# Will this change to a Trainium2 kernel pass its check?

The kernel runs 3 model parts in a row (ast, sdxl, stablelm) on the 8 cores of one Trainium2 chip. It is written with Tile and Bass and kept as a source tree under src/, which a build step joins into one file. The check builds it, runs it in the instruction-level simulator with the race detector on, and compares the outputs with a reference. The source before the change passes.

## The change

~~~diff
--- a/src/ast/attention.py
+++ b/src/ast/attention.py
@@ -20,6 +20,7 @@
             here = slice(at, at + size)
             ahead.added(at, size, s.do("dve", env.nc.vector.tensor_copy, x[:, here], env.tile("a.xin")[:, here]))
         ahead.end()
+        heads.prepare(s)
 def gather(env, i):
     Gathered(env, f"a{i}.1", cfg.COLS, cfg.GATHER_WAVES).send()
 def attend(env, i, cols):
--- a/src/ast/layer.py
+++ b/src/ast/layer.py
@@ -1,5 +1,5 @@
 from src.ast import attention, config as cfg, mlp, weights
-from src.common import consts, heads, publish
+from src.common import consts, publish
 def loads(env):
     parts = (("wqkv", weights.qkv), ("wof", weights.out), ("wup", weights.up), ("wdown", weights.down))
     return [(f"a{i}.{name}", lambda i=i, make=make: make(env, i)) for i in range(cfg.LAYERS) for name, make in parts]
@@ -23,5 +23,4 @@
     consts.load(env)
     cols.load_first()
     attention.first(env, cols)
-    heads.prepare(env)
 
--- a/src/common/heads.py
+++ b/src/common/heads.py
@@ -14,12 +14,12 @@
         Buffer("v", [PART, TOKENS // PART, SLOTS, PART], BF16, first, last),
         *(Buffer(f"vt{i}", [PART, TOKENS], BF16, first, last) for i in (0, 1)),
     ]
-def prepare(env):
-    memset = env.nc.vector.memset
-    memset(env.tile("k")[HEAD:], 0.0)
-    memset(env.tile("k")[HEAD : HEAD + 1], 1.0)
-    memset(env.tile("v")[:, :, :, HEAD:], 1.0)
-    memset(env.tile("q")[HEAD:], 0.0)
+def prepare(s):
+    tile, memset = s.env.tile, s.env.nc.vector.memset
+    zero = s.do("dve", memset, tile("k")[HEAD:], 0.0)
+    s.do("dve", memset, tile("k")[HEAD : HEAD + 1], 1.0, needs=(zero,))
+    s.do("dve", memset, tile("q")[HEAD:], 0.0)
+    s.do("dve", memset, tile("v")[:, :, :, HEAD:], 1.0)
 def clear_maxima(env):
     env.nc.vector.memset(env.tile("q")[HEAD : HEAD + 1], 0.0)
 class PairSplit:
--- a/src/schedule.py
+++ b/src/schedule.py
@@ -1,6 +1,6 @@
 STAGES = (
     ["setup", "a0.norm", "a.vectors", "a0.qkv", "a0.attn", "s.vectors", "l.vectors", "a0.out", "a0.mnorm", "a0.up", "a0.down", "s.columns", "a0.sum"]
-    + ["a1.norm", "s.memory", "a1.qkv", "a1.attn", "a1.out", "a1.mnorm", "a1.up", "a1.down", "l.tables", "a1.sum"]
+    + ["a1.norm", "s.memory", "a1.qkv", "a1.attn", "a1.out", "a1.mnorm", "a1.up", "a1.down", "l.tables", "s.heads", "a1.sum"]
     + ["s.norm", "s.qkv", "s.attn", "s.out", "a.publish", "s.cross", "s.cout", "s.mnorm", "s.up", "s.down", "s.sum"]
     + ["l.norm", "s.publish", "l.qkv", "l.attn", "l.out", "l.end"]
 )
--- a/src/sdxl/config.py
+++ b/src/sdxl/config.py
@@ -12,7 +12,8 @@
 EPS = "eps5"
 PAIR, ALL = ("core_a", "core_b"), ("core_a", "core_b", "hbm")
 SHARDING = {
-    **{f"sdxl_w_{n}": (None, PAIR) for n in ("q", "k", "v", "ck", "cv")},
+    **{f"sdxl_w_{n}": (None, PAIR) for n in ("q", "k", "v")},
+    **{f"sdxl_w_{n}": (None, ALL) for n in ("ck", "cv")},
     "sdxl_w_gate": (None, ALL),
     "sdxl_b_gate": (ALL,),
     "sdxl_w_up": (None, ALL),
--- a/src/sdxl/cross.py
+++ b/src/sdxl/cross.py
@@ -5,15 +5,12 @@
 from src.common.heads import HIGH, LOW, SCALE
 from src.common.softmax import exponential, negated_max
 from src.sdxl import config as cfg, mlp
-from src.sdxl.memory import place
 PAIRS = cfg.WIDTH // PART
 PER = 5
 def key(env, head):
-    core, slot = place(head)
-    return env.tile("s.cks")[:, core, slot, :]
+    return env.tile("s.ck")[:, head % 2, head // 2, :]
 def value(env, head):
-    core, slot = place(head)
-    return env.tile("s.cvs")[:, core, slot, :]
+    return env.tile("s.cv")[:, head, :]
 def follow(env, cols):
     columns = env.tile("s.ch")
     return Follow(env, env.tile("s.x")[:], env.tile("s.cn")[:], "work1", cfg.EPS, lambda k: columns[:, k, :], cfg.COLS // 2, lambda k: cols.col("g_c", k), lambda k: cols.col("b_c", k))
--- a/src/sdxl/layer.py
+++ b/src/sdxl/layer.py
@@ -14,6 +14,7 @@
         "s.vectors": lambda: cols.load(),
         "s.columns": lambda: cols.turn(),
         "s.memory": lambda: memory.make(env),
+        "s.heads": lambda: memory.spread(env),
         "s.norm": lambda: (attention.gather(env), enter(env, env.tile("y0"))),
         "s.qkv": lambda: attention.attend(env),
         "s.attn": lambda: attention.send(env),
--- a/src/sdxl/memory.py
+++ b/src/sdxl/memory.py
@@ -1,30 +1,30 @@
-from src.common.heads import HIGH, LOW
 from src.common.matmul import accumulate
-from src.common.project import weights_first
-from src.common.shapes import BF16, F32, HEAD, PART
+from src.common.shapes import BF16, CORES, F32, HEAD, PART
 from src.sdxl import config as cfg
+EACH = cfg.WIDTH // CORES
 def make(env):
-    nc, raw, mem, weight = env.nc, env.tile("s.memr"), env.tile("s.mem"), env.tile("s.wckv")
+    nc, raw, mem, weight, mine = env.nc, env.tile("s.memr"), env.tile("s.mem"), env.tile("s.wckv"), env.tile("s.kv")
     for first in range(0, cfg.MEM_COLS, 8):
         turned = env.arena.psum("one", [PART, 8, PART], BF16)
         for j in range(8):
             nc.tensor.transpose(turned[:, j, :], raw[:, (first + j) * PART : (first + j + 1) * PART], env.tile("ident")[:])
         nc.vector.tensor_copy(mem[:, first : first + 8, :], turned[:])
-    k, v = env.tile("s.ck"), env.tile("s.cv")
+    out = env.arena.psum("one", [PART, 512], F32)
+    accumulate(env, out[:, : 2 * EACH], [(mem[:, j, :], weight[:, j, :]) for j in range(cfg.MEM_COLS)])
+    nc.vector.tensor_copy(mine[:], out[:, : 2 * EACH])
+    flat = "p r c -> p (r c)"
+    keys, values = (env.tile(name)[:].rearrange(flat).rearrange("p (r c) -> p r c", r=CORES) for name in ("s.keys", "s.values"))
+    env.exchange.gather([(keys, mine[:, :EACH]), (values, mine[:, EACH:])])
+def spread(env):
+    nc, keys, values, k, v = env.nc, env.tile("s.keys"), env.tile("s.values"), env.tile("s.ck"), env.tile("s.cv")
     nc.vector.memset(k[HEAD : HEAD + 1], 1.0)
     nc.vector.memset(v[:, :, HEAD:], 1.0)
-    for cols, places in ((slice(0, PART), ((LOW, 0), (HIGH, 1))), (slice(PART, cfg.MINE), ((LOW, 2),))):
-        out = weights_first(env, weight, cols, cfg.MEM_COLS, lambda k, _: mem[:, k, :], 1, cfg.MEM)
-        for rows, slot in places:
-            nc.vector.tensor_copy(k[:HEAD, slot, :], out.piece(0, rows))
-    out = env.arena.psum("one", [PART, 512], F32)
-    vals = slice(cfg.MINE, 2 * cfg.MINE)
-    accumulate(env, out[:, : cfg.MINE], [(mem[:, j, :], weight[:, j, vals]) for j in range(cfg.MEM_COLS)])
-    nc.vector.tensor_copy(v[:, :, :HEAD], out[:, : cfg.MINE].rearrange("p (n e) -> p n e", e=HEAD))
-    flat = "p n e -> p (n e)", "p r n e -> p r (n e)"
-    keys, vals = env.tile("s.cks"), env.tile("s.cvs")
-    env.exchange.gather([(keys[:].rearrange(flat[1]), k[:].rearrange(flat[0])), (vals[:].rearrange(flat[1]), v[:].rearrange(flat[0]))])
-def place(head):
-    pair, i = divmod(head, 5)
-    return (2 * pair, i) if i < 3 else (2 * pair + 1, i - 3)
+    flat = keys[:].rearrange("p r c -> p (r c)")
+    for first in range(0, cfg.COLS, 5):
+        turned = env.arena.psum("one", [PART, 8, PART], BF16)
+        for j in range(5):
+            nc.tensor.transpose(turned[:, j, :], flat[:, (first + j) * PART : (first + j + 1) * PART], env.tile("ident")[:])
+        nc.vector.tensor_copy(k[:HEAD, 0, first : first + 5, :], turned[:HEAD, :5, :])
+        nc.vector.tensor_copy(k[:HEAD, 1, first : first + 5, :], turned[HEAD:, :5, :])
+    nc.vector.tensor_copy(v[:, :, :HEAD], values[:].rearrange("p r c -> p (r c)").rearrange("p (n e) -> p n e", e=HEAD))
 
--- a/src/sdxl/plan.py
+++ b/src/sdxl/plan.py
@@ -5,16 +5,17 @@
 from src.sdxl import config as cfg
 COLUMNS = 6 * cfg.COLS + 2 * cfg.HIDDEN
 WAVES = (4, 3, 2, 1)
-SLOTS = cfg.WHOLE + 1
 def memory():
+    each = cfg.WIDTH // CORES
     return [
-        Buffer("s.wckv", [PART, cfg.MEM_COLS, 2 * cfg.MINE], BF16, "a0.up", "s.memory"),
+        Buffer("s.wckv", [PART, cfg.MEM_COLS, 2 * each], BF16, "a0.up", "s.memory"),
         Buffer("s.memr", [PART, cfg.MEM_COLS * PART], BF16, "a0.up", "s.memory"),
         Buffer("s.mem", [PART, cfg.MEM_COLS, PART], BF16, "s.memory", "s.memory"),
-        Buffer("s.ck", [HEAD + 1, SLOTS, cfg.MEM], BF16, "s.memory", "a1.qkv"),
-        Buffer("s.cv", [PART, SLOTS, HEAD + 1], BF16, "s.memory", "a1.qkv"),
-        Buffer("s.cks", [HEAD + 1, CORES, SLOTS, cfg.MEM], BF16, "s.memory", "s.cross"),
-        Buffer("s.cvs", [PART, CORES, SLOTS, HEAD + 1], BF16, "s.memory", "s.cross"),
+        Buffer("s.kv", [PART, 2 * each], BF16, "s.memory", "a1.qkv"),
+        Buffer("s.keys", [PART, CORES, each], BF16, "a0.up", "s.heads"),
+        Buffer("s.values", [PART, CORES, each], BF16, "a0.up", "s.heads"),
+        Buffer("s.ck", [HEAD + 1, 2, cfg.COLS, cfg.MEM], BF16, "s.heads", "s.cross"),
+        Buffer("s.cv", [PART, 2 * cfg.COLS, HEAD + 1], BF16, "s.heads", "s.cross"),
     ]
 def cross():
     pairs = cfg.WIDTH // PART
--- a/src/sdxl/weights.py
+++ b/src/sdxl/weights.py
@@ -1,6 +1,6 @@
 from src.common.columns import Columns
 from src.common.heads import PairSplit
-from src.common.shapes import HEAD, PART
+from src.common.shapes import CORES, HEAD, PART
 from src.sdxl import config as cfg
 from src.sdxl.plan import COLUMNS
 BY_BLOCK = "(k p) c -> p k c"
@@ -15,8 +15,9 @@
     tile = env.tile("s.wqkv")
     return two(env, tile, "k", 0, 256) + two(env, tile, "q", 128, 320) + two(env, tile, "v", 384, 512)
 def cross_memory(env):
-    tile = env.tile("s.wckv")
-    return [(env.tile("s.memr")[:], env.ins["sdxl_mem"][:, :])] + two(env, tile, "ck", 0, 128) + two(env, tile, "cv", 192, 320)
+    tile, each = env.tile("s.wckv"), cfg.WIDTH // CORES
+    halves = [(tile[:, :, i * each : (i + 1) * each], env.ins[f"sdxl_w_{n}"].rearrange(BY_BLOCK, p=PART)) for i, n in enumerate(("ck", "cv"))]
+    return [(env.tile("s.memr")[:], env.ins["sdxl_mem"][:, :]), *halves]
 def out(env):
     size = cfg.WHOLE * HEAD
     view = env.ins["sdxl_w_o"].rearrange("(j r) c -> r j c", r=2 * size + HEAD)
--- a/src/stablelm/attention.py
+++ b/src/stablelm/attention.py
@@ -25,7 +25,7 @@
         s.warm(banks.flat(0), cfg.WARM)
         work = Projection(s, banks, cols, Gathered(env, "l", cfg.COLS, cfg.GATHER_WAVES))
         heads = Heads(s, banks, work.ready, outs)
-        work.run([lambda i=i: heads.scores(i) for i in range(cfg.HEADS)])
+        work.run([lambda i=i: heads.scores(i) for i in (0, 1)])
         heads.run()
 def send(env):
     env.exchange.gather([(env.tile(f"l.mall{j}")[:], env.tile(f"l.m{j}")[:]) for j in range(BLOCKS)])
--- a/src/stablelm/causal.py
+++ b/src/stablelm/causal.py
@@ -66,14 +66,14 @@
     def run(self):
         n = len(self.outs)
         self.turn(0)
-        self.turn(1)
         for i in range(n):
             self.weigh(i)
             if i + 2 < n:
-                self.turn(i + 2)
+                self.scores(i + 2)
+            if i + 1 < n:
+                self.turn(i + 1)
             if i:
-                self.sum(i - 1)
                 self.divide(i - 1)
-        self.sum(n - 1)
+            self.sum(i)
         self.divide(n - 1)
 
--- a/src/stablelm/plan.py
+++ b/src/stablelm/plan.py
@@ -18,8 +18,8 @@
         Buffer("l.mask", [PART, 2, PART], BF16, "l.tables", "l.qkv"),
         Buffer("l.odd.raw", [SHARD, WINDOW + PART], F32, "l.vectors", "l.tables"),
         Buffer("l.odd", [SHARD, WINDOW + PART], BF16, "l.tables", "l.out"),
-        Buffer("l.cos", [PART, cfg.TOKENS], F32, "l.tables", "l.qkv"),
-        Buffer("l.sin", [PART, cfg.TOKENS], F32, "l.tables", "l.qkv"),
+        Buffer("l.cos", [PART, cfg.TOKENS], BF16, "l.tables", "l.qkv"),
+        Buffer("l.sin", [PART, cfg.TOKENS], BF16, "l.tables", "l.qkv"),
     ]
 def buffers():
     return [
@@ -31,7 +31,7 @@
         Buffer("l.wqkv", [PART, cfg.COLS, 3 * cfg.MINE], BF16, "s.up", "l.qkv"),
         Buffer("l.wo", [PART, cfg.COLS, cfg.MINE], BF16, "s.up", "l.out"),
         *(Buffer(f"l.flat{i}", [PART, cfg.TOKENS], BF16, "l.qkv", "l.qkv") for i in range(4)),
-        *(Buffer(f"l.{n}{i}", [PART, cfg.TOKENS], F32, "l.qkv", "l.qkv") for i in range(4) for n in ("straight", "crossed")),
+        *(Buffer(f"l.{n}{i}", [PART, cfg.TOKENS], BF16, "l.qkv", "l.qkv") for i in range(4) for n in ("straight", "crossed")),
         Buffer("l.qbias", [PART, 2], F32, "l.tables", "l.qkv"),
         *(Buffer(f"l.m{i}", [PART, cfg.TOKENS], BF16, "l.qkv", "l.out") for i in range(cfg.MINE // PART)),
         *(Buffer(f"l.mall{i}", [PART, CORES, cfg.TOKENS], BF16, "l.attn", "l.out") for i in range(cfg.MINE // PART)),
--- a/src/stablelm/project.py
+++ b/src/stablelm/project.py
@@ -15,7 +15,7 @@
         for part in most:
             for bank in range(len(ORDER)):
                 self.product(bank, part, part is most[0], False)
-        later = {4: [scores[0]], 5: [scores[1]], 6: scores[2:]}
+        later = {4: [scores[0]], 5: [scores[1]], 6: []}
         for bank, (kind, j) in enumerate(ORDER):
             made = self.product(bank, final, False, True)
             follow = self.values(j, bank, made) if kind == "v" else self.rotate(kind, j, bank, made)
@@ -35,16 +35,16 @@
         bias, scale = (self.cols.col("b_k", j), 1.0) if kind == "k" else (env.tile("l.qbias")[:, j : j + 1], SCALE)
         out = s.do("act", nc.scalar.activation, flat[:], self.banks.flat(bank)[:, :n], ACT.Identity, bias=bias, scale=scale, needs=(made,))
         self.banks.release(bank, 1, out)
-        along = s.do("pool", nc.gpsimd.tensor_tensor, out=straight[:], in0=flat[:], in1=env.tile("l.cos")[:], op=ALU.mult, needs=(out,))
+        along = s.do("dve", nc.vector.tensor_tensor, out=straight[:], in0=flat[:], in1=env.tile("l.cos")[:], op=ALU.mult, needs=(out,))
         def follow():
             other = 6 + bank % 2
             swapped = s.matmul(self.banks.flat(other)[:, :n], env.tile("l.rotate")[:], flat[:], needs=(out, *self.banks.needs(other)), mark=True)
             cross = s.do("dve", nc.vector.tensor_tensor, out=crossed[:], in0=self.banks.flat(other)[:, :n], in1=env.tile("l.sin")[:], op=ALU.mult, needs=(swapped,))
             self.banks.release(other, 1, cross)
-            for i, (engine, queue) in enumerate((("dve", nc.vector), ("pool", nc.gpsimd))):
+            for i in (0, 1):
                 rows, slot = slice(i * HEAD, (i + 1) * HEAD), 2 * j + i
-                token = s.do(engine, queue.tensor_tensor, out=env.tile(kind)[:HEAD, slot, :n], in0=straight[rows, :], in1=crossed[rows, :], op=ALU.add, needs=(along, cross))
-                self.ready[kind, slot] = token
+                dst = env.tile(kind)[:HEAD, slot, :n]
+                self.ready[kind, slot] = s.do("dve", nc.vector.tensor_tensor, out=dst, in0=straight[rows, :], in1=crossed[rows, :], op=ALU.add, needs=(along, cross))
         return follow
     def values(self, j, bank, made):
         s, env, nc, n = self.s, self.env, self.env.nc, cfg.TOKENS
~~~

## Review

The diff reorders turn, scores, weigh, sum and divide in run() of src/stablelm/causal.py and stops handing scores[2:] to the projection in src/stablelm/project.py. From that hunk: which waits, bank releases and marks do scores, turn, weigh, sum and divide use, and can the new issue order on an engine make one of them wait on a later instruction?

~~~text
$ cat -n src/stablelm/causal.py | sed -n '1,80p'
1	from src.common.shapes import ACT, ALU, AXIS, HEAD, PART
2	from src.stablelm import config as cfg
3	from src.stablelm.plan import ROWS
4	N = cfg.TOKENS
5	LATE = 256
6	class Heads:
7	    def __init__(self, s, banks, ready, outs):
8	        self.s, self.env, self.banks, self.ready, self.outs = s, s.env, banks, ready, outs
9	        self.mask, self.ident = s.env.tile("l.mask"), s.env.tile("ident")
10	        self.least, self.row, self.weighed, self.summed, self.mixed = {}, {}, {}, {}, {}
11	    def work(self, name, i):
12	        return self.env.tile(f"{name}{i % 2}")
13	    def masked(self, out, lhs, rhs, at, kind, needs):
14	        size = out.shape[0]
15	        self.s.matmul(out, lhs, rhs, True, False, needs)
16	        return self.s.matmul(out[:, at : at + size], self.ident[:size, :size], self.mask[:size, kind, :size], False, True, mark=True)
17	    def score(self, i, b):
18	        s, (at, size), bank = self.s, ROWS[b], b % 2
19	        out = self.banks.flat(bank)[:size, : at + size]
20	        q, k = self.env.tile("q")[:, i, at : at + size], self.env.tile("k")[:, i, : at + size]
21	        made = self.masked(out, q, k, at, 0, (self.ready["q", i], self.ready["k", i], *self.banks.needs(bank)))
22	        neg = self.least_of(i, b)[:size]
23	        self.least[i] = s.do("dve", self.env.nc.vector.tensor_reduce, out=neg, in_=out, axis=AXIS.X, op=ALU.max, negate=True, needs=(made,))
24	        self.banks.release(bank, 1, self.least[i])
25	    def least_of(self, i, b):
26	        column = i % 2 * len(ROWS) + b
27	        return self.env.tile(f"neg{i // 2}")[:, column : column + 1]
28	    def turn(self, i):
29	        s, bank = self.s, 6 + i % 2
30	        row, needs = self.banks.flat(bank)[:1, :N], (self.least[i], *self.banks.needs(bank))
31	        for b, (at, size) in enumerate(ROWS):
32	            turned = s.matmul(row[:, at : at + size], self.least_of(i, b)[:size], self.ident[:size, :size], needs=needs, mark=b == len(ROWS) - 1)
33	        self.row[i] = s.do("dve", self.env.nc.vector.tensor_copy, self.env.tile("q")[HEAD : HEAD + 1, i, :N], row, needs=(turned,))
34	        self.banks.release(bank, 1, self.row[i])
35	    def place(self, i, b):
36	        first = 2 + i % 2 * 2
37	        return (first, 0) if b == 0 else (first + 1, (b - 1) * LATE)
38	    def weigh(self, i):
39	        s, weights, outs, made = self.s, self.work("weights", i), [], []
40	        for b, (at, size) in enumerate(ROWS):
41	            bank, column = self.place(i, b)
42	            outs.append(self.banks.flat(bank)[:size, column : column + N - at])
43	            needs = (self.row[i], *(self.banks.needs(bank) if column == 0 else ()))
44	            made.append(self.masked(outs[b], self.env.tile("k")[:, i, at : at + size], self.env.tile("q")[:, i, at:N], 0, 1, needs))
45	        for b, (at, size) in enumerate(ROWS):
46	            needs = (made[0] if b == 0 else made[-1], self.summed.get(i - 2))
47	            token = s.do("act", self.env.nc.scalar.activation, weights[:size, b, at:N], outs[b], ACT.Exp, needs=needs)
48	            self.weighed[i, b] = token
49	        for b in range(len(ROWS)):
50	            self.banks.release(self.place(i, b)[0], 1, token)
51	    def sum(self, i):
52	        s, weights, bank = self.s, self.work("weights", i), 6 + i % 2
53	        for b, (at, size) in enumerate(ROWS):
54	            needs = (self.weighed[i, b], self.ready["v", i // 2], *(self.banks.needs(bank) if b == 0 else ()))
55	            last = b == len(ROWS) - 1
56	            self.summed[i] = s.matmul(self.banks.flat(bank)[:, at:N], self.env.tile("v")[:size, b, i, :], weights[:size, b, at:N], b == 0, last, needs, last)
57	    def divide(self, i):
58	        s, nc, rinv, sums = self.s, self.env.nc, self.work("rinv", i)[:, :N], self.banks.flat(6 + i % 2)
59	        log = s.do("act", nc.scalar.activation, rinv, sums[HEAD:, :N], ACT.Ln, needs=(self.summed[i], self.mixed.get(i - 2)))
60	        inverse = s.do("act", nc.scalar.activation, rinv, rinv, ACT.Exp, scale=-1.0, needs=(log,))
61	        self.mixed[i] = s.do("dve", nc.vector.tensor_tensor, out=self.outs[i], in0=sums[:HEAD, :N], in1=rinv, op=ALU.mult, needs=(inverse,))
62	        self.banks.release(6 + i % 2, 1, self.mixed[i], inverse)
63	    def scores(self, i):
64	        for b in range(len(ROWS)):
65	            self.score(i, b)
66	    def run(self):
67	        n = len(self.outs)
68	        self.turn(0)
69	        self.turn(1)
70	        for i in range(n):
71	            self.weigh(i)
72	            if i + 2 < n:
73	                self.turn(i + 2)
74	            if i:
75	                self.sum(i - 1)
76	                self.divide(i - 1)
77	        self.sum(n - 1)
78	        self.divide(n - 1)
~~~

The lines showed turn(i) and sum(i) both on bank 6 + i % 2, and divide(i) as its reader. The new order issues sum(0), then turn(2), then divide(0), all on bank 6. Other hazards: late scores on banks 0 and 1, heads.prepare in s, s.keys and s.ck placement, gather layout, BF16 tables. The call banks.needs leads to the bank code, likely src/common/banks.py: does needs name a reader not yet issued?

~~~text
$ cat -n src/common/banks.py | sed -n '1,40p'
1	from src.common.shapes import F32, PART
2	TILES = ((0, 2), (2, 2), (4, 2), (6, 2))
3	COLUMNS = 512
4	class Banks:
5	    def __init__(self, env):
6	        self.tiles = [(first, count, env.arena.banks(first, [PART, count, COLUMNS], F32)) for first, count in TILES]
7	        self.free = [()] * 8
8	    def view(self, bank, count=1):
9	        for first, n, tile in self.tiles:
10	            if first <= bank and bank + count <= first + n:
11	                return tile[:, bank - first : bank - first + count, :]
12	        raise AssertionError((bank, count))
13	    def flat(self, bank):
14	        return self.view(bank)[:, 0, :]
15	    def needs(self, bank, count=1):
16	        return [token for i in range(bank, bank + count) for token in self.free[i]]
17	    def release(self, bank, count, *tokens):
18	        for i in range(bank, bank + count):
19	            self.free[i] = tokens
~~~

Lines 15 to 19 of src/common/banks.py answer no: needs returns the tokens last passed to release, so turn(2) gets the tokens row[0] left, not a reader of sum(0) that is issued later. The next question, from the calls to s.do, s.matmul and heads.prepare(s) in the diff: where are do, matmul and the class of s defined, and which blocks does each open?

~~~text
$ grep -rnE 'def (do|matmul|warm|mark|finish|end|__exit__|__enter__|contract|gather|prepare|wait|emit)\(|Streams?\(|tile_critical|class .*(Stream|Script|Arena|Exchange)' src
src/main.py:39:        env.exchange, env.stream = Exchange(env), Stream(env)
src/sdxl/mlp.py:14:def gather(env):
src/sdxl/attention.py:15:def gather(env):
src/common/section.py:20:    def __enter__(self):
src/common/section.py:22:        self.body = self.env.tc.tile_critical(name=self.name, done=self.done)
src/common/section.py:25:    def __exit__(self, *error):
src/common/section.py:44:    def mark(self, engine, instruction):
src/common/section.py:51:    def do(self, engine, call, *args, needs=(), **kwargs):
src/common/section.py:57:    def matmul(self, out, lhs, rhs, start=True, stop=True, needs=(), mark=False):
src/common/section.py:67:    def warm(self, out, count, needs=()):
src/common/arena.py:28:class Arena:
src/common/stream.py:2:class Stream:
src/common/stream.py:14:        with self.env.tc.tile_critical(name="load_" + name, done={(arrived, 16 * len(loads)): [t[:] for t in tiles.values()]}):
src/common/exchange.py:5:class Exchange:
src/common/exchange.py:18:    def gather(self, pairs):
src/common/follow.py:15:    def end(self):
src/common/follow.py:46:    def end(self):
src/common/heads.py:17:def prepare(env):
src/ast/mlp.py:15:def gather(env, i):
src/ast/attention.py:23:def gather(env, i):
src/stablelm/attention.py:14:def gather(env):
src/stablelm/attention.py:48:def end(env):
~~~

The grep placed do at line 51 and matmul at line 57 of src/common/section.py, in a section that opens a tile_critical at line 22. The question: are instructions emitted in call order, and how do needs become semaphore waits, so that the order of turn(2), the row copy and divide(0) on the PE, DVE and ACT queues can be told?

~~~text
$ cat -n src/common/section.py | sed -n '1,75p'
1	ENGINES = ("pe", "act", "dve", "pool")
2	class Token:
3	    def __init__(self, engine, value):
4	        self.engine, self.value = engine, value
5	class Semaphores:
6	    def __init__(self, env, sets=2):
7	        self.sets = [{e: env.tc.alloc_semaphore(f"section{i}_{e}") for e in ENGINES} for i in range(sets)]
8	        self.turn = 0
9	    def take(self):
10	        self.turn += 1
11	        return self.sets[self.turn % len(self.sets)]
12	class Section:
13	    def __init__(self, env, name):
14	        self.env, self.name, self.sems = env, name, env.semaphores.take()
15	        nc = env.nc
16	        self.queues = {"pe": nc.tensor, "act": nc.scalar, "dve": nc.vector, "pool": nc.gpsimd}
17	        self.count, self.seen, self.tiles = dict.fromkeys(ENGINES, 0), {}, {}
18	        self.last = {e: {} for e in ENGINES}
19	        self.open = {e: set() for e in ENGINES}
20	    def __enter__(self):
21	        self.done = {}
22	        self.body = self.env.tc.tile_critical(name=self.name, done=self.done)
23	        self.body.__enter__()
24	        return self
25	    def __exit__(self, *error):
26	        assert error[0] or not any(self.open.values()), f"{self.name}: the last matmul does not count"
27	        for engine in ENGINES:
28	            for name, value in self.last[engine].items():
29	                self.done.setdefault((self.sems[engine], value), []).append(self.tiles[name][:])
30	            if self.count[engine]:
31	                self.done.setdefault((self.sems[engine], self.count[engine]), [])
32	        return self.body.__exit__(*error)
33	    def need(self, engine, *tokens):
34	        for token in tokens:
35	            if token is not None and self.seen.get((engine, token.engine), 0) < token.value:
36	                self.queues[engine].wait_ge(self.sems[token.engine], token.value)
37	                self.seen[engine, token.engine] = token.value
38	    def touch(self, engine, aps):
39	        for ap in aps:
40	            name = getattr(getattr(ap, "tensor", None), "name", None)
41	            if name in self.env.arena.by_tensor:
42	                self.tiles[name] = self.env.arena.by_tensor[name]
43	                self.open[engine].add(name)
44	    def mark(self, engine, instruction):
45	        instruction.then_inc(self.sems[engine], 1)
46	        self.count[engine] += 1
47	        for name in self.open[engine]:
48	            self.last[engine][name] = self.count[engine]
49	        self.open[engine].clear()
50	        return Token(engine, self.count[engine])
51	    def do(self, engine, call, *args, needs=(), **kwargs):
52	        if engine == "pool" and self.count[engine]:
53	            needs = (*needs, Token(engine, self.count[engine]))
54	        self.need(engine, *needs)
55	        self.touch(engine, (*args, *kwargs.values()))
56	        return self.mark(engine, call(*args, **kwargs))
57	    def matmul(self, out, lhs, rhs, start=True, stop=True, needs=(), mark=False):
58	        self.need("pe", *needs)
59	        self.touch("pe", (out, lhs, rhs))
60	        instruction = self.env.nc.tensor.matmul(out, lhsT=lhs, rhs=rhs, start=start, stop=stop)
61	        return self.mark("pe", instruction) if mark else None
62	    def accumulate(self, out, pairs, needs=(), start=True, stop=True, mark=True):
63	        last, token = len(pairs) - 1, None
64	        for i, (lhs, rhs) in enumerate(pairs):
65	            token = self.matmul(out, lhs, rhs, start and i == 0, stop and i == last, needs if i == 0 else (), mark and i == last)
66	        return token
67	    def warm(self, out, count, needs=()):
68	        zeros = self.env.tile("zeros")
69	        for i in range(count):
70	            self.matmul(out, zeros[:, : out.shape[0]], zeros[:, : out.shape[1]], needs=needs, mark=i == count - 1)
~~~

Lines 51 to 61 of src/common/section.py answer: calls are emitted at once in call order, and on PE, DVE and ACT a section's waits come from the needs passed in; on pool, do adds the last pool token. So the copy of row[2], waiting on turn(2), precedes the product of divide(0) on DVE. Next, from the diff's heads.prepare(s) and from n = len(self.outs): is heads imported in src/ast/attention.py, does src/ast/layer.py use it otherwise, and how many outs does src/stablelm/attention.py pass?

~~~text
$ grep -rnE '\bheads\.|import .*\bheads\b|outs = |^HEADS =|^TOKENS =|^MINE =|^ROWS =|\bHeads\(|\bcausal\b|^ORDER|^WHOLE =|^WIDTH|^WIDTH, |^COLS|^MEM|^HEAD,|^HEAD =|^PART' src
src/main.py:6:from src.common import consts, heads, mlp, units
src/main.py:28:        *heads.buffers(FIRST, LAST),
src/sdxl/config.py:2:WIDTH = 1280
src/sdxl/config.py:4:COLS = WIDTH // PART
src/sdxl/config.py:5:MEM = 128
src/sdxl/config.py:6:MEM_COLS = 2048 // PART
src/sdxl/config.py:7:WHOLE = 2
src/sdxl/config.py:8:MINE = (WHOLE + 1) * HEAD
src/sdxl/attention.py:1:from src.common import heads, products, qkv, rows
src/sdxl/attention.py:19:    outs = [env.tile(f"s.mu{u}") for u in range(len(UNIT_SLOTS))]
src/sdxl/attention.py:43:    outs = [env.tile(f"s.mu{u}") for u in range(len(UNIT_SLOTS))]
src/sdxl/attention.py:48:    heads.clear_maxima(env)
src/common/rows.py:9:        outs = [banks.flat(i)[:SHARD, :size] for i, (_, size) in enumerate(cuts)]
src/common/env.py:5:        self.tc, self.nc, self.ins, self.outs = tc, tc.nc, ins, outs
src/common/shapes.py:3:PART = 128
src/common/shapes.py:4:TOKENS = 768
src/common/shapes.py:6:HEAD = 64
src/ast/config.py:3:WIDTH = 768
src/ast/config.py:4:COLS = WIDTH // PART
src/ast/config.py:5:WHOLE = 1
src/ast/layer.py:2:from src.common import consts, heads, publish
src/ast/layer.py:26:    heads.prepare(env)
src/ast/attention.py:2:from src.common import heads, products, qkv, rows
src/ast/attention.py:27:    outs = [env.tile(f"a{i}.mu{u}") for u in range(3)]
src/ast/attention.py:47:    outs = [env.tile(f"a{i}.mu{u}") for u in range(3)]
src/ast/attention.py:51:    heads.clear_maxima(env)
src/stablelm/config.py:2:WIDTH = 2048
src/stablelm/config.py:3:COLS = WIDTH // PART
src/stablelm/config.py:4:TOKENS = 320
src/stablelm/config.py:6:HEADS = 32 // CORES
src/stablelm/config.py:7:MINE = HEADS * HEAD
src/stablelm/causal.py:8:        self.s, self.env, self.banks, self.ready, self.outs = s, s.env, banks, ready, outs
src/stablelm/project.py:8:ORDER = (("k", 0), ("q", 0), ("k", 1), ("q", 1), ("v", 0), ("v", 1))
src/stablelm/plan.py:6:ROWS = blocks(cfg.TOKENS, PART)
src/stablelm/attention.py:7:from src.stablelm.causal import Heads
src/stablelm/attention.py:22:    outs = [mixed[i // 2][i % 2 * HEAD : (i % 2 + 1) * HEAD, :] for i in range(cfg.HEADS)]
src/stablelm/attention.py:27:        heads = Heads(s, banks, work.ready, outs)
src/stablelm/attention.py:28:        work.run([lambda i=i: heads.scores(i) for i in range(cfg.HEADS)])
src/stablelm/attention.py:29:        heads.run()
~~~

The grep answers: src/ast/attention.py imports heads at line 2, src/ast/layer.py used it at line 26, which the diff removes, and HEADS is 32 over CORES, with one out each. From turn(2) writing row 0 of bank 6 and divide(0) reading the rows from HEAD on ACT without a wait between them, the question is: where does the library decide which accesses to one PSUM bank conflict, and by which partitions?

~~~text
$ grep -rnE 'race[_ ]detect|detect_race|class .*Race|RaceCondition|zero_region|bank.*conflict' lib/concourse
(library or docs, not printed)
~~~

The grep shows that race_detector.pyi under lib/concourse declares a separate exception for PSUM bank conflicts at line 44 and the detector class at line 112. The question from there: does the detector object when PE writes row 0 of a bank while ACT or DVE reads other rows of that bank with nothing ordering the two?

~~~text
$ cat -n lib/concourse/race_detector.pyi | sed -n '38,117p'
(library or docs, not printed)
~~~

Line 45 of race_detector.pyi says such accesses clash inside one quadrant of 32 partitions: row 0 is in another quadrant than the rows from 64 that Ln reads. Whether one engine's order counts was not shown. Next hazard: from the diff's gather of (keys, mine) in src/sdxl/memory.py, does gather in src/common/exchange.py accept those shapes, and what order of cores does it write?

~~~text
$ cat -n src/common/exchange.py | sed -n '1,60p'
1	from concourse import mybir
2	from concourse.libnrt import CoreAddress, get_dma_mask_from_physical, logical_to_physical_core_id
3	from src.common.shapes import CORES
4	EVERYONE = [list(range(CORES))]
5	class Exchange:
6	    def __init__(self, env):
7	        self.env, self.last, self.sent = env, None, 0
8	    def send(self, waves, kind, pattern, settle=False):
9	        tc = self.env.tc
10	        targets = [dst for wave in waves for dst, _ in wave]
11	        with tc.collective(replica_groups=EVERYONE, shared_outs=targets, sems=len(waves)) as group:
12	            for i, (arrived, wave) in enumerate(zip(group.sems, waves)):
13	                count = 0
14	                for dst, src in wave:
15	                    count += group.remote_dma_broadcast_einops(dst, src, remote_sem=arrived, **{kind: pattern})
16	                held = settle and i == len(waves) - 1
17	                self.last = group.wait_inc(arrived, count, acquire=[dst for dst, _ in wave], block_collective=held)
18	    def gather(self, pairs):
19	        self.send([[pair] for pair in pairs], "repeat", "R p f -> S p R f")
20	    def swap(self, waves, settle=False):
21	        self.send(waves, "rearrange", "R p S f -> S p R f", settle)
22	    def on_first(self, work):
23	        for arm in self.env.tc.SwitchCoreId([mybir.EngineType.SP]):
24	            if arm.logical % CORES == 0:
25	                work(self.env.nc.sync)
26	    def to_first(self, pairs):
27	        tc, targets = self.env.tc, [dst for dst, _ in pairs]
28	        self.sent += 1
29	        with (
30	            tc.issue_after(self.last.ins),
31	            tc.collective(replica_groups=EVERYONE, shared_outs=targets, sems=len(pairs), stream=("first", self.sent)) as group,
32	        ):
33	            for arm in tc.SwitchCoreId([mybir.EngineType.Pool]):
34	                rank = arm.logical % CORES
35	                chip = [logical_to_physical_core_id(arm.logical - rank + r, arm.node_id_4) for r in range(CORES)]
36	                masks = [get_dma_mask_from_physical(core, chip[0]) for core in chip]
37	                first = CoreAddress.from_physical(chip[0])
38	                if not rank:
39	                    group.wait_entry_barrier(synchronizes=[])
40	                for arrived, (dst, src) in zip(group.sems, pairs):
41	                    if rank:
42	                        group.remote_dma(dst[:, rank - 1, :], src, remote_sem=arrived, pid=first.pnc, routing_id=first.rid, dma_engine_mask=masks[rank])
43	                    else:
44	                        group.wait_inc(arrived, sum(mask.bit_count() for mask in masks[1:]), acquire=[dst])
~~~

Lines 18 and 19 of src/common/exchange.py show gather writes the source of rank R to dst[:, R, :], which fits keys and values of CORES by each; line 11 gives targets to the collective, whose freeing rule was not printed. Next, from Buffer in src/sdxl/plan.py and by_tensor in the section: how does src/common/arena.py place buffers by stage, such as s.keys, s.values and s.ck with their longer life?

~~~text
$ cat -n src/common/arena.py | sed -n '1,80p'
1	from src.common.shapes import F32
2	ALIGN = 64
3	class Buffer:
4	    def __init__(self, name, shape, dtype, first, last):
5	        self.name, self.shape, self.dtype = name, shape, dtype
6	        self.first, self.last = first, last
7	        size = 4 if dtype == F32 else 2
8	        for n in shape[1:]:
9	            size *= n
10	        self.bytes = -(-size // ALIGN) * ALIGN
11	        self.offset = None
12	def place(buffers, stages):
13	    number = {s: i for i, s in enumerate(stages)}
14	    spans = {b.name: (number[b.first], number[b.last]) for b in buffers}
15	    done, top = [], 0
16	    for b in sorted(buffers, key=lambda b: (spans[b.name][0] - spans[b.name][1], -b.bytes)):
17	        lo, hi = spans[b.name]
18	        busy = sorted((o.offset, o.offset + o.bytes) for o in done if spans[o.name][0] <= hi and lo <= spans[o.name][1])
19	        at = 0
20	        for start, end in busy:
21	            if at + b.bytes <= start:
22	                break
23	            at = max(at, end)
24	        b.offset = at
25	        done.append(b)
26	        top = max(top, at + b.bytes)
27	    return top
28	class Arena:
29	    def __init__(self, tc, stack, buffers, stages, limit):
30	        used = place(buffers, stages)
31	        assert used <= limit, f"SBUF plan takes {used} of {limit} bytes per partition"
32	        self.used, self.buffers, self.live = used, {b.name: b for b in buffers}, {}
33	        assert len(self.buffers) == len(buffers)
34	        self.by_tensor, self.turn = {}, dict.fromkeys(GROUPS, 0)
35	        self.pool = stack.enter_context(tc.sbuf_pool(name="arena", bufs=1))
36	        self.psum_pool = stack.enter_context(tc.psum_pool(name="banks", bufs=1))
37	    def known(self, tile):
38	        self.by_tensor[tile[:].tensor.name] = tile
39	        return tile
40	    def tile(self, name):
41	        if name not in self.live:
42	            b = self.buffers[name]
43	            self.live[name] = self.known(self.pool.tile(b.shape, b.dtype, name=name.replace(".", "_"), offset=b.offset))
44	        return self.live[name]
45	    def banks(self, first, shape, dtype=F32):
46	        return self.known(self.psum_pool.tile(shape, dtype, name=f"bank{first}", offset=first * BANK_BYTES))
47	    def psum(self, group, shape, dtype=F32):
48	        firsts = GROUPS[group]
49	        self.turn[group] += 1
50	        return self.banks(firsts[self.turn[group] % len(firsts)], shape, dtype)
51	BANK_BYTES = 2048
52	GROUPS = {"wide": (0, 2), "one": (4, 5, 6, 7)}
~~~

Lines 12 to 27 of src/common/arena.py give buffers whose stage spans overlap separate offsets, and line 31 refuses a plan above the limit; the total for this plan was not printed. Next hazard, from the diff's hunk in src/stablelm/project.py: scores(2) and scores(3) now follow the projection. Are ready["q"], ready["k"] and ready["v"] set when run() of the heads starts, who releases banks 0, 1, 6 and 7 last, and can any wait there meet a later instruction?

~~~text
$ cat -n src/stablelm/project.py | sed -n '1,62p'
1	from src.common.heads import SCALE
2	from src.common.shapes import ACT, ALU, HEAD, PART
3	from src.stablelm import config as cfg
4	from src.stablelm.plan import ROWS
5	SPAN = -(-cfg.TOKENS // cfg.SENT)
6	WIDE = SPAN * cfg.SENT
7	BLOCKS = cfg.MINE // PART
8	ORDER = (("k", 0), ("q", 0), ("k", 1), ("q", 1), ("v", 0), ("v", 1))
9	class Projection:
10	    def __init__(self, s, banks, cols, source):
11	        self.s, self.env, self.banks, self.cols, self.source = s, s.env, banks, cols, source
12	        self.ready = {}
13	    def run(self, scores):
14	        *most, final = self.source.rounds()
15	        for part in most:
16	            for bank in range(len(ORDER)):
17	                self.product(bank, part, part is most[0], False)
18	        later = {4: [scores[0]], 5: [scores[1]], 6: scores[2:]}
19	        for bank, (kind, j) in enumerate(ORDER):
20	            made = self.product(bank, final, False, True)
21	            follow = self.values(j, bank, made) if kind == "v" else self.rotate(kind, j, bank, made)
22	            later.setdefault(bank + 1, []).insert(0, follow)
23	            for call in later.get(bank, ()):
24	                call()
25	        for call in later[len(ORDER)]:
26	            call()
27	    def product(self, bank, part, begin, end):
28	        kind, j = ORDER[bank]
29	        at, weight = "kqv".index(kind) * cfg.MINE + j * PART, self.env.tile("l.wqkv")
30	        pairs = [(weight[:, k, at : at + PART], self.source.tokens(k, slice(0, SPAN))) for k in part]
31	        return self.s.accumulate(self.banks.flat(bank)[:, :WIDE], pairs, (), begin, end, end)
32	    def rotate(self, kind, j, bank, made):
33	        s, env, nc, n = self.s, self.env, self.env.nc, cfg.TOKENS
34	        flat, straight, crossed = (env.tile(f"l.{name}{bank}") for name in ("flat", "straight", "crossed"))
35	        bias, scale = (self.cols.col("b_k", j), 1.0) if kind == "k" else (env.tile("l.qbias")[:, j : j + 1], SCALE)
36	        out = s.do("act", nc.scalar.activation, flat[:], self.banks.flat(bank)[:, :n], ACT.Identity, bias=bias, scale=scale, needs=(made,))
37	        self.banks.release(bank, 1, out)
38	        along = s.do("pool", nc.gpsimd.tensor_tensor, out=straight[:], in0=flat[:], in1=env.tile("l.cos")[:], op=ALU.mult, needs=(out,))
39	        def follow():
40	            other = 6 + bank % 2
41	            swapped = s.matmul(self.banks.flat(other)[:, :n], env.tile("l.rotate")[:], flat[:], needs=(out, *self.banks.needs(other)), mark=True)
42	            cross = s.do("dve", nc.vector.tensor_tensor, out=crossed[:], in0=self.banks.flat(other)[:, :n], in1=env.tile("l.sin")[:], op=ALU.mult, needs=(swapped,))
43	            self.banks.release(other, 1, cross)
44	            for i, (engine, queue) in enumerate((("dve", nc.vector), ("pool", nc.gpsimd))):
45	                rows, slot = slice(i * HEAD, (i + 1) * HEAD), 2 * j + i
46	                token = s.do(engine, queue.tensor_tensor, out=env.tile(kind)[:HEAD, slot, :n], in0=straight[rows, :], in1=crossed[rows, :], op=ALU.add, needs=(along, cross))
47	                self.ready[kind, slot] = token
48	        return follow
49	    def values(self, j, bank, made):
50	        s, env, nc, n = self.s, self.env, self.env.nc, cfg.TOKENS
51	        vt, out = env.tile(f"vt{j}")[:, :n], self.banks.flat(bank)[:, : len(ROWS) * PART].rearrange("p (b c) -> p b c", c=PART)
52	        flat = s.do("act", nc.scalar.activation, vt, self.banks.flat(bank)[:, :n], ACT.Identity, bias=self.cols.col("b_v", j), needs=(made,))
53	        def follow():
54	            for b, (at, size) in enumerate(ROWS):
55	                turned = s.matmul(out[:size, b, :], vt[:, at : at + size], env.tile("ident")[:], needs=(flat,), mark=b == len(ROWS) - 1)
56	            whole = cfg.TOKENS // PART
57	            for size, part in ((PART, slice(0, whole)), (cfg.TOKENS % PART, slice(whole, whole + 1))):
58	                dst = env.tile("v")[:size, part, 2 * j : 2 * j + 2, :HEAD]
59	                token = s.do("act", nc.scalar.copy, dst, out[:size, part, :].rearrange("p b (n e) -> p b n e", e=HEAD), needs=(turned,))
60	            self.ready["v", j] = token
61	            self.banks.release(bank, 1, token)
62	        return follow
~~~

Lines 18 to 26 answer: ready for q, k and v is set before heads.run(), banks 0 to 3 are released by ACT at line 37 unless a later score takes them, 6 and 7 by cross at line 43, all issued earlier. Next hazard, from the diff's BF16 l.cos and l.sin and the removed s.cks and s.cvs: who writes the tables, and does anything in src/ still name the removed tiles or place?

~~~text
$ grep -rnE 'l\.cos|l\.sin|"cos"|"sin"|s\.cks|s\.cvs|place\(head|import place|s\.ck"|s\.cv"|cfg\.MINE.*ck|plan import.*SLOTS|_limit|limit\b|Arena\(' src
src/main.py:38:        env.arena = Arena(tc, stack, all_buffers(), STAGES, SBUF_BYTES)
src/sdxl/cross.py:8:from src.sdxl.memory import place
src/sdxl/cross.py:12:    core, slot = place(head)
src/sdxl/cross.py:13:    return env.tile("s.cks")[:, core, slot, :]
src/sdxl/cross.py:15:    core, slot = place(head)
src/sdxl/cross.py:16:    return env.tile("s.cvs")[:, core, slot, :]
src/sdxl/plan.py:14:        Buffer("s.ck", [HEAD + 1, SLOTS, cfg.MEM], BF16, "s.memory", "a1.qkv"),
src/sdxl/plan.py:15:        Buffer("s.cv", [PART, SLOTS, HEAD + 1], BF16, "s.memory", "a1.qkv"),
src/sdxl/plan.py:16:        Buffer("s.cks", [HEAD + 1, CORES, SLOTS, cfg.MEM], BF16, "s.memory", "s.cross"),
src/sdxl/plan.py:17:        Buffer("s.cvs", [PART, CORES, SLOTS, HEAD + 1], BF16, "s.memory", "s.cross"),
src/sdxl/memory.py:13:    k, v = env.tile("s.ck"), env.tile("s.cv")
src/sdxl/memory.py:25:    keys, vals = env.tile("s.cks"), env.tile("s.cvs")
src/sdxl/memory.py:27:def place(head):
src/common/arena.py:29:    def __init__(self, tc, stack, buffers, stages, limit):
src/common/arena.py:31:        assert used <= limit, f"SBUF plan takes {used} of {limit} bytes per partition"
src/build.py:3:The modules import each other as usual, by full path: "from src.common.arena import place", "from src.common import arena".
src/stablelm/project.py:38:        along = s.do("pool", nc.gpsimd.tensor_tensor, out=straight[:], in0=flat[:], in1=env.tile("l.cos")[:], op=ALU.mult, needs=(out,))
src/stablelm/project.py:42:            cross = s.do("dve", nc.vector.tensor_tensor, out=crossed[:], in0=self.banks.flat(other)[:, :n], in1=env.tile("l.sin")[:], op=ALU.mult, needs=(swapped,))
src/stablelm/plan.py:21:        Buffer("l.cos", [PART, cfg.TOKENS], F32, "l.tables", "l.qkv"),
src/stablelm/plan.py:22:        Buffer("l.sin", [PART, cfg.TOKENS], F32, "l.tables", "l.qkv"),
src/stablelm/rotary.py:27:    for i, name in enumerate(("cos", "sin")):
src/stablelm/rotary.py:38:    for i, name in enumerate(("cos", "sin")):
~~~

The grep shows s.cks, s.cvs, place(head) and its import in src/sdxl named on lines that the diff replaces; its SLOTS patterns were not a search for every SLOTS. No writer of the tables was printed, but src/stablelm/rotary.py loops over cos and sin at lines 27 and 38. The question from there: does it write l.cos and l.sin with engines that may round to BF16, or by a copy that needs F32?

~~~text
$ cat -n src/stablelm/rotary.py | sed -n '1,50p'
1	import numpy as np
2	from src.common.consts import NEVER
3	from src.common.heads import SCALE
4	from src.common.shapes import ALU, BF16, F32, HEAD, PART, SHARD, blocks
5	from src.stablelm import config as cfg
6	from src.stablelm.plan import EARLIEST, WINDOW
7	LOW = cfg.TURNED // 2
8	def constants():
9	    table = np.zeros((PART, 2 * PART + 2), np.float32)
10	    for head in range(0, PART, HEAD):
11	        for j in range(LOW):
12	            low, high = head + j, head + LOW + j
13	            table[high, low], table[low, high] = -1.0, 1.0
14	            table[j, PART + low] = table[j, PART + high] = 1.0
15	        table[head + cfg.TURNED : head + HEAD, 2 * PART] = 1.0
16	    return table
17	def load(env):
18	    nc = env.nc
19	    nc.sync.dma_start(out=env.tile("l.raw")[:], in_=nc.inline_tensor(constants(), name="rotary_table")[:, :])
20	    upper = np.triu(np.full((PART, PART), NEVER, np.float32), 1)
21	    masks = nc.inline_tensor(np.stack([upper, upper.T], 1), name="causal_table")
22	    nc.sync.dma_start(out=env.tile("l.masks")[:], in_=masks[:, :, :])
23	    odd = np.zeros((SHARD, WINDOW + PART), np.float32)
24	    for i in range(cfg.SENT):
25	        odd[2 * i + 1, EARLIEST + i] = 1.0
26	    nc.sync.dma_start(out=env.tile("l.odd.raw")[:], in_=nc.inline_tensor(odd, name="odd_table")[:, :])
27	    for i, name in enumerate(("cos", "sin")):
28	        for b, (at, size) in enumerate(blocks(cfg.TOKENS, PART)):
29	            nc.sync.dma_start(out=env.tile("l.angles")[:size, i, b, :], in_=env.ins[f"stablelm_{name}"][at : at + size, :])
30	def tables(env, cols):
31	    cols.turn()
32	    nc, angles, turned, raw = env.nc, env.tile("l.angles"), env.tile("l.turned"), env.tile("l.raw")
33	    nc.vector.tensor_scalar_mul(env.tile("l.qbias")[:], env.tile("l.cols")[:, cols.at["b_q"] : cols.at["b_q"] + 2], SCALE)
34	    nc.vector.tensor_copy(env.tile("l.odd")[:], env.tile("l.odd.raw")[:])
35	    nc.vector.tensor_copy(env.tile("l.mask")[:], env.tile("l.masks")[:])
36	    nc.vector.tensor_copy(env.tile("l.rotate")[:], raw[:, :PART])
37	    nc.vector.tensor_copy(env.tile("l.pick")[:], raw[:LOW, PART : 2 * PART])
38	    for i, name in enumerate(("cos", "sin")):
39	        columns = env.arena.psum("one", [PART, 512], BF16)
40	        for b, (at, size) in enumerate(blocks(cfg.TOKENS, PART)):
41	            nc.tensor.transpose(columns[:LOW, at : at + size], angles[:size, i, b, :], env.tile("ident")[:size, :size])
42	        nc.vector.tensor_copy(turned[:, i, :], columns[:LOW, : cfg.TOKENS])
43	        spread = env.arena.psum("one", [PART, 512], F32)
44	        nc.tensor.matmul(spread[:, : cfg.TOKENS], lhsT=env.tile("l.pick")[:], rhs=turned[:, i, :], start=True, stop=True)
45	        rest = raw[:, 2 * PART + i : 2 * PART + i + 1]
46	        nc.vector.tensor_scalar(out=env.tile(f"l.{name}")[:], in0=spread[:, : cfg.TOKENS], scalar1=rest, scalar2=None, op0=ALU.add)
~~~

Lines 38 to 46 of src/stablelm/rotary.py answer: the tables are written by vector tensor_scalar from an F32 PSUM tile, not by a copy that needs F32. Open are the SBUF total, the collective's freeing rule, same-engine ordering in the detector and the tolerance. Against these stands the overwritten row in bank 6: does the check report it as wrong values?

## Verdict

1. In src/stablelm/causal.py the change issues sum(0), weigh(1), scores(3), turn(2), divide(0). Lines 29, 52 and 58 put turn(2), sum(0) and divide(0) on bank 6.
2. Before, turn(2) preceded sum(0), and divide(0) followed sum(0) directly.
3. Now nothing guards the sums: needs in src/common/banks.py returns the last released tokens, and sum releases nothing. turn(2) waits on least[2] and the old row[0].
4. src/common/section.py emits in call order. PE writes sum(0), then turn(2) overwrites row 0. On DVE the copy of row[2] waits for turn(2) and precedes the product of divide(0), which therefore reads the negated maxima of head 2 as channel 0 of head 0. Turn(3) does the same to head 1 in bank 7.
5. Ln reads from row 64, another quadrant than row 0, so the bank rule in race_detector.pyi does not apply; the product follows through DVE order. A data race is less likely, though same-engine ordering was not read.
6. Late scores: project.py sets ready and issues bank releases before heads.run(), so no cycle was found.
7. The gather pattern fits the keys and values, and rotary.py fills the BF16 tables by DVE.
8. Open: SBUF total, collective freeing and tolerance. The heaviest risk is the overwritten row, likely finite but wrong.

Forecast: wrong values.

## The check

~~~text
tile_stack_ast_sdxl_stablelm.py: 46 modules, 1807 lines
Relative error of output 0 in the simulator: 3.862e-03
Relative error of output 1 in the simulator: 4.693e-03
Relative error of output 2 in the simulator: 5.753e-02
E   AssertionError: relative error 5.753148e-02 > 2e-2 in output 2
E   assert 0.05753147854207779 < 0.02
1 failed
~~~

## Finding the cause

The check names output 2 with relative error 5.753e-02 above 2e-2, while outputs 0 and 1 stay below 5e-3, and no race, refusal or memory message is printed. The overwritten row in banks 6 and 7 is therefore the likely cause. The question now: does issuing divide(i - 1) before turn(i + 1) bring output 2 under the limit?

The likely cause is run() in src/stablelm/causal.py. Turn(i + 1) and sum(i - 1) share bank 6 + (i + 1) % 2 (lines 29 and 52 of the printed source), and divide(i - 1) reads that bank. The change puts turn(i + 1) between sum(i - 1) and divide(i - 1). sum passes nothing to release, so banks.needs gives turn(2) the tokens of row[0], and PE overwrites row 0 of sum(0) with negated maxima. The DVE copy of row[2] waits for that, and the product of divide(0) follows it on DVE, so channel 0 of head 0 is wrong; turn(3) spoils head 1 in bank 7. With divide first, its release hands turn the tokens mixed and inverse.

~~~diff
--- a/src/stablelm/causal.py
+++ b/src/stablelm/causal.py
@@ -70,10 +70,10 @@
             self.weigh(i)
             if i + 2 < n:
                 self.scores(i + 2)
+            if i:
+                self.divide(i - 1)
             if i + 1 < n:
                 self.turn(i + 1)
-            if i:
-                self.divide(i - 1)
             self.sum(i)
         self.divide(n - 1)
 
~~~

The kernel likely passes: turn(2) and turn(3) then wait for the products of divide(0) and divide(1), no wait points to a later instruction, and output 2 likely falls below 2e-2, near the errors of the other outputs.

~~~text
tile_stack_ast_sdxl_stablelm.py: 46 modules, 1807 lines
Relative error of output 0 in the simulator: 3.862e-03
Relative error of output 1 in the simulator: 4.693e-03
Relative error of output 2 in the simulator: 4.715e-03
1 passed
~~~

The fix was run again with one part left out at a time (lines of the changed kernel):
- src/stablelm/causal.py:73: needed; without it: E   AssertionError: Releasing unallocated Tile BassTileRelease(name='I-8307', opcode='TileRelease', engine=EngineType.SP, debug=OpDebugInfo(op_name=None, tensorizer_id=None, filename='
- src/stablelm/causal.py:75: needed; without it: E   concourse.bass_interp.WorkerRaceCondition: Worker process crashed during simulation: 1 (exit code 1), 2 (exit code 1), 3 (exit code 1), 4 (exit code 1), 5 (exit code 1), 6 (exit code 1), 7 (exit c

## Why

In the changed run() of src/stablelm/causal.py, turn(2) was issued between sum(0) and divide(0), all on bank 6, and turn(3) between sum(1) and divide(1) on bank 7. sum releases nothing and divide releases only afterwards, so needs in src/common/banks.py gave these turns older tokens. PE thus wrote over row 0 of the sums, and the DVE copy of that row stood ahead of divide's product. Output 2 failed at 5.753e-02 against 2e-2; with only divide(i - 1) moved ahead of turn(i + 1), it passed at 4.715e-03. The runs isolate that order but do not print the overwritten row.

In the source before the change and in the version that passed, divide(i) followed sum(i) with no turn on their bank between them; in the failing version one came between for heads 0 and 1.

Read before the verdict: src/stablelm/causal.py:1-80, src/common/banks.py:1-40, src/common/section.py:1-75, lib/concourse/race_detector.pyi:38-117, src/common/exchange.py:1-60, src/common/arena.py:1-80, src/stablelm/project.py:1-62, src/stablelm/rotary.py:1-50.
